# Will this change to a Trainium2 kernel pass its check?

The kernel runs 3 model parts in a row (bertl, olmo1, exaone) on the 8 cores of one Trainium2 chip. It is written with Tile and Bass and kept as a source tree under src/, which a build step joins into one file. The check builds it, runs it in the instruction-level simulator with the race detector on, and compares the outputs with a reference. The source before the change passes.

## The change

~~~diff
--- a/src/schedule.py
+++ b/src/schedule.py
@@ -44,7 +44,6 @@
         o_tables.columns(k)
         b_out.spread(k, ("g_a", "b_a"))
         b_out.residual(k)
-        e_loads.past(k, "k", 0, 2, gate=(k.pe[0], 1))
         bridge(k, 5, 8)
         b_out.add(k, "A")
         b_out.norm(k, "A", A)
@@ -58,8 +57,8 @@
     o_fold.run(k, "q")
     bridge(k, 3, 6)
     o_loads.projections(k, "kv", gate=(k.pe[1], 1))
-    e_loads.past(k, "k", 2, 3)
-    with meeting(k, [*got["A"], *got["B"], t["o_ng"]], sems=4) as m:
+    e_loads.past(k, "k", 0, 3)
+    with meeting(k, [*got["A"], t["o_ng"]], sems=3) as m:
         b_ffn.up(k, "A")
         for i in (0, 2):
             b_ffn.down(k, "A", i, i + 2)
@@ -73,8 +72,7 @@
         o_enter.norm(k)
         b_ffn.down(k, "B", 1, 2)
         o_enter.flip(k)
-        gather(m, 3, t["o_ng"][:], t["o_nt"][:])
-        scatter(m, 2, got["B"], out["B"])
+        gather(m, 2, t["o_ng"][:], t["o_nt"][:])
     o_fold.run(k, "v")
     o_tables.run(k)
     o_enter.residual(k)
@@ -82,29 +80,29 @@
 def olmo1(k):
     t = k.t
     o_loads.gain(k)
-    o_loads.hidden(k, "g", range(6), gate=(k.pe[3], 1))
+    o_loads.hidden(k, "g", range(8), gate=(k.pe[3], 1))
     out, got = ({n: [t[f"o_{x}{n}{h}"] for h in range(2)] for n in "AB"} for x in "sg")
     late = {i: o_attend.Late(k, i) for i in (2, 3)}
-    with meeting(k, [*got["A"], *got["B"], t["o_hgA"]], sems=3) as m:
+    share, late_share = ([t[f"b_{x}{p}"] for p in pieces("B")] for x in "sg")
+    with meeting(k, [*got["A"], *got["B"], t["o_hgA"], *late_share], sems=4) as m:
+        scatter(m, 3, late_share, share)
         o_attend.first(k)
         o_out.project(k, "A")
         scatter(m, 0, got["A"], out["A"])
         o_attend.rest(k)
-        e_keys.run(k, 0, 2)
-        o_attend.second(k)
-        e_keys.run(k, 2, 4)
-        late[2].score()
         o_out.spread(k)
-        o_loads.hidden(k, "g", (6, 7), gate=(k.pe[1], 1))
+        e_keys.run(k, 0, 4)
         o_out.add(k, "A")
         o_out.norm(k, "A")
         o_out.flip(k, "A")
         gather(m, 2, t["o_hgA"][:], t["o_htA"][:])
+        o_attend.second(k)
+        b_close.run(k, "B")
+        late[2].score()
+        e_keys.run(k, 4, 6)
         late[2].turn()
-        b_close.run(k, "B")
-        e_keys.run(k, 4, 6)
+        e_keys.run(k, 6, 8)
         late[2].mix()
-        e_keys.run(k, 6, 8)
         late[3].score()
         o_loads.hidden(k, "u", range(8), gate=(k.pe[0], 1))
         o_loads.down(k, 2, 8)
@@ -116,21 +114,22 @@
         o_out.project(k, "B")
         scatter(m, 1, got["B"], out["B"])
     y0 = {n: k.nc.dram_tensor(f"y0{n}", [8, 128, g.width], BF) for n, g in GROUPS}
-    o_ffn.gates(k, 3, 7)
+    o_ffn.gates(k, 3, 8)
     e_attend.clear(k)
+    o_ffn.ups(k, 0, 2)
     o_out.add(k, "B")
     o_loads.down(k, 0, 2)
     e_loads.queries(k)
     e_loads.past(k, "v", 0, 4)
     with meeting(k, [t["o_hgB"], *y0.values()]) as m:
-        o_ffn.gates(k, 7, 8)
+        o_ffn.ups(k, 2, 3)
         o_out.norm(k, "B")
-        o_ffn.ups(k, 0, 2)
+        o_ffn.ups(k, 3, 5)
         o_out.flip(k, "B")
         gather(m, 0, t["o_hgB"][:], t["o_htB"][:])
         for i, n in enumerate("AB"):
             gather(m, 1 + i, y0[n][:, :, :], t[f"b_y0{n}"][:])
-        o_ffn.ups(k, 2, 8)
+        o_ffn.ups(k, 5, 8)
     store_y0(k, y0)
 def shares_of(k, name):
     return ([[k.t[f"o_d{x}{name}{h}{i}"] for h in range(2)] for i in range(3)] for x in "sg")
@@ -182,30 +181,31 @@
     e_out.add_norm(k, "a", True)
     o_ffn.gate_up(k, "B", 13, 14)
     e_out.flip(k)
-    o_ffn.gate_up(k, "B", 14, 15)
+    o_ffn.gate_up(k, "B", 14, 16)
     e_ffn.run(k)
-    o_ffn.gate_up(k, "B", 15, 16)
     send, recv = shares_of(k, "B")
     with meeting(k, [*sum(recv, []), t["e_parts1"], t["o_allA"], *(t[f"o_allB{i}"] for i in range(3))], sems=8) as m:
+        o_ffn.down(k, "B", 0)
+        scatter(m, 0, recv[0], send[0])
+        send_rows(k, m, 4)
+        store_rows(k, "A")
+        o_ffn.down(k, "B", 1)
+        scatter(m, 1, recv[1], send[1])
         e_out.partial(k, "m", [f"e_wd{i}" for i in range(4)], "e_hid")
         gather_rows(m, 3, t["e_parts1"][:], t["e_part"][:])
-        send_rows(k, m, 4)
-        store_rows(k, "A")
-        o_ffn.down(k, "B", 0)
-        scatter(m, 0, recv[0], send[0])
-        e_out.total(k, "m", "e_parts1")
-        o_ffn.down(k, "B", 1)
-        scatter(m, 1, recv[1], send[1])
-        e_out.add_norm(k, "m", False)
         o_close.run(k, "B", (0,))
+        send_rows(k, m, 5, 0)
+        store_rows(k, "B", 0)
         o_ffn.down(k, "B", 2)
         scatter(m, 2, recv[2], send[2])
+        o_close.run(k, "B", (1,))
+        send_rows(k, m, 6, 1)
+        store_rows(k, "B", 1)
+        e_out.total(k, "m", "e_parts1")
+        e_out.add_norm(k, "m", False)
+        o_close.run(k, "B", (2,))
+        send_rows(k, m, 7, 2)
         for q in range(4):
             k.stores.put(k.outs[2][:, q * 512 : q * 512 + 512], t["e_xb"][32 * q : 32 * q + 16, :])
-        send_rows(k, m, 5, 0)
-        store_rows(k, "B", 0)
-        for i in (1, 2):
-            o_close.run(k, "B", (i,))
-            send_rows(k, m, 5 + i, i)
-            store_rows(k, "B", i)
+        store_rows(k, "B", 2)
 
~~~

## Review

The change moves loads, gathers, scatters and meetings in src/schedule.py. What order does the old schedule give from line 1 to 80?

~~~text
$ cat -n src/schedule.py | sed -n '1,80p'
1	from src.bertl import attend as b_attend, close as b_close, ffn as b_ffn, flip as b_flip, loads as b_loads, out as b_out
2	from src.bertl import plan as b_plan
3	from src.bertl.config import A, B, GROUPS, pieces
4	from src.common import consts
5	from src.common.base import BF
6	from src.common.exchange import gather, gather_rows, meeting, scatter
7	from src.common.first import Stores
8	from src.common.warm import bridge
9	from src.exaone import attend as e_attend, ffn as e_ffn, keys as e_keys, loads as e_loads, out as e_out
10	from src.exaone import plan as e_plan, qkv as e_qkv
11	from src.olmo1 import attend as o_attend, close as o_close, enter as o_enter, ffn as o_ffn, fold as o_fold, loads as o_loads, out as o_out
12	from src.olmo1 import plan as o_plan, qkv as o_qkv, tables as o_tables
13	from src.olmo1.config import PARTS
14	LIFE = ["start", "b_flip", "b_qkv", "b_attend", "b_out", "b_up", "b_down", "b_close", "o_enter", "o_qkv", "o_attend", "o_out", "e_keys"]
15	LIFE += ["o_ffnA", "o_closeA", "e_qkv", "e_attend", "e_flip", "e_mix", "e_out", "e_norm", "e_ffn", "e_close", "o_upB", "o_downB", "o_closeB", "end"]
16	def place(k, arena):
17	    for table in (consts.table("start", "end"), b_plan.table(), o_plan.table(), e_plan.table()):
18	        arena.place(table, LIFE)
19	def run(k):
20	    bertl(k)
21	    olmo1(k)
22	    group_b(k)
23	def bertl(k):
24	    t = k.t
25	    b_loads.first(k)
26	    k.stores = Stores(k)
27	    consts.make(k.nc, t)
28	    b_loads.vectors(k)
29	    o_loads.first(k)
30	    e_loads.first(k)
31	    e_qkv.tables(k)
32	    b_loads.hidden(k, gate=(k.pe[2], 3))
33	    b_loads.own(k)
34	    o_loads.projections(k, "q")
35	    bridge(k, 7, 14)
36	    b_flip.run(k)
37	    out, got = ({n: [t[f"b_{x}{p}"] for p in pieces(n)] for n in "AB"} for x in "sg")
38	    with meeting(k, [*got["A"], *got["B"], t["b_xgA"], t["b_xgB"]], sems=4) as m:
39	        b_attend.run(k)
40	        b_out.project(k, "A")
41	        scatter(m, 0, got["A"], out["A"])
42	        b_out.project(k, "B")
43	        scatter(m, 1, got["B"], out["B"])
44	        o_tables.columns(k)
45	        b_out.spread(k, ("g_a", "b_a"))
46	        b_out.residual(k)
47	        e_loads.past(k, "k", 0, 2, gate=(k.pe[0], 1))
48	        bridge(k, 5, 8)
49	        b_out.add(k, "A")
50	        b_out.norm(k, "A", A)
51	        b_out.add(k, "B")
52	        b_out.flip(k, "A", A)
53	        gather(m, 2, t["b_xgA"][:], t["b_x1tA"][:])
54	        b_out.norm(k, "B", B)
55	        b_out.flip(k, "B", B)
56	        gather(m, 3, t["b_xgB"][:], t["b_x1tB"][:])
57	    b_out.spread(k, ("g_m", "b_m"))
58	    o_fold.run(k, "q")
59	    bridge(k, 3, 6)
60	    o_loads.projections(k, "kv", gate=(k.pe[1], 1))
61	    e_loads.past(k, "k", 2, 3)
62	    with meeting(k, [*got["A"], *got["B"], t["o_ng"]], sems=4) as m:
63	        b_ffn.up(k, "A")
64	        for i in (0, 2):
65	            b_ffn.down(k, "A", i, i + 2)
66	            scatter(m, i // 2, got["A"][i : i + 2], out["A"][i : i + 2])
67	        b_ffn.up(k, "B")
68	        o_fold.run(k, "k")
69	        o_loads.output(k, gate=(k.pe[3], 1))
70	        e_loads.past(k, "k", 3, 4)
71	        b_close.run(k, "A")
72	        b_ffn.down(k, "B", 0, 1)
73	        o_enter.norm(k)
74	        b_ffn.down(k, "B", 1, 2)
75	        o_enter.flip(k)
76	        gather(m, 3, t["o_ng"][:], t["o_nt"][:])
77	        scatter(m, 2, got["B"], out["B"])
78	    o_fold.run(k, "v")
79	    o_tables.run(k)
80	    o_enter.residual(k)
~~~

Lines 14-77 showed one phase list LIFE for placement, and the old group B scatter at line 77 inside the meeting of line 62. Which offsets and phases does src/bertl/plan.py give to the group B shares and to the tiles of the close that the change moves?

~~~text
$ cat -n src/bertl/plan.py | sed -n '1,37p'
1	from src.bertl.config import GROUPS, SPREAD, pieces
2	from src.common.arena import KB
3	from src.common.base import BF, F32, P
4	def table():
5	    rows = [(f"b_x{i}", (99 + 2 * i) * KB, (P, 1024), BF, "start", "b_flip") for i in range(6)]
6	    rows += [(f"b_xt{b}", (111 + 6 * b) * KB, (P, 8, 384), BF, "b_flip", "b_attend") for b in range(2)]
7	    rows += [(f"b_w{n}", (123 + 2 * i) * KB, (P, 8, P), BF, "start", "b_attend") for i, n in enumerate("qkv")]
8	    for b in range(2):
9	        rows += [(f"b_{n}t{b}", 129 * KB + 768 * (2 * i + b), (P, 384), BF, "b_qkv", "b_attend") for i, n in enumerate("qk")]
10	        rows += [(f"b_v{b}", 132 * KB + 768 * b, (P, 3, P), BF, "b_qkv", "b_attend")]
11	        rows += [(f"b_r{b}", 145 * KB + 512 + 768 * b, (P, 384), BF, "b_attend", "b_attend")]
12	        rows += [(f"b_pT{b}", 136 * KB + 512 + 4608 * b, (P, 2, 3, 384), BF, "b_attend", "b_attend")]
13	    rows += [("b_p", 133 * KB + 512, (P, 2, 2, 384), BF, "b_attend", "b_attend"), ("b_sm", 192 * KB + 512, (P, 2, 4), F32, "b_attend", "b_attend"), ("b_inv", 192 * KB + 544, (P, 6, 2), BF, "b_attend", "b_attend")]
14	    rows += [("b_wo", 147 * KB, (P, 1024), BF, "start", "b_out")]
15	    for i, n in enumerate(SPREAD):
16	        rows += [(f"b_{n}A", (183 + i) * KB, (P, 512), BF, "b_attend", "b_close"), (f"b_{n}B", 15 * KB + 512 * i, (P, 256), BF, "b_attend", "o_out")]
17	    rows += [("b_vecA", 3 * KB, (2, 6, 512), BF, "start", "b_close"), ("b_vecB", 12 * KB, (4, 6, 256), BF, "start", "o_out")]
18	    rows += [("b_xo", 189 * KB, (96, 1024), BF, "start", "b_out")]
19	    rows += [(f"b_b{n}", 192 * KB + 32 * i, (P, 4 if n == "up" else 1), F32, "start", "b_down") for i, n in enumerate(("q", "k", "up"))]
20	    rows += [("b_bv", 192 * KB + 256, (P, P), BF, "start", "b_attend")]
21	    rows += [("b_mixT", 199 * KB + 512, (P, 6, P), BF, "b_attend", "b_out")]
22	    rows += [("b_wup", 35 * KB, (P, 8, 512), BF, "start", "b_down"), ("b_wdn", 43 * KB, (P, 4, 1024), BF, "start", "o_enter")]
23	    for n, g in GROUPS:
24	        a = n == "A"
25	        rows += [
26	            (f"b_z{n}", (195 if a else 17) * KB, (P, g.width), F32, "b_out", "b_close" if a else "o_out"),
27	            (f"b_hid{n}", (63 if a else 67) * KB, (P, 4, 8 * g.tok), BF, "b_up", "b_down" if a else "o_enter"),
28	            (f"b_x1{n}", 93 * KB + (0 if a else 1024), (P, g.width), BF, "b_out", "o_out"),
29	            (f"b_st{n}", 98 * KB + (0 if a else 64), (P, 12), F32, "b_out", "o_out"),
30	            (f"b_y0{n}", 204 * KB + (0 if a else 1024), (P, g.width), BF, "b_close", "o_out"),
31	        ]
32	    for n, at, to in (("A", 94 * KB + 512, 51), ("B", 95 * KB + 512, 59)):
33	        width = 512 if n == "A" else 256
34	        rows += [(f"b_x1t{n}", at, (P, width), BF, "b_out", "b_up"), (f"b_xg{n}", to * KB, (P, 8, width), BF, "b_out", "b_down")]
35	    for i, n in enumerate((*pieces("A"), *pieces("B"))):
36	        rows += [(f"b_{x}{n}", (at + 2 * i) * KB, (P, 1024), BF, "b_attend", last) for x, at, last in (("s", 69, "o_enter"), ("g", 81, "o_out" if n in pieces("B") else "b_close"))]
37	    return rows
~~~

Which offsets and phases does src/olmo1/plan.py give to its tiles, so that they can be set against the group B shares?

~~~text
$ cat -n src/olmo1/plan.py | sed -n '1,43p'
1	from src.common.arena import KB
2	from src.common.base import BF, F32, P
3	def table():
4	    rows = [(f"o_raw{n}", at * KB, (P, 16, 256), BF, first, "o_qkv") for n, at, first in (("q", 155, "start"), ("k", 139, "b_up"), ("v", 147, "b_up"))]
5	    rows += [("o_fold", 163 * KB, (P, 4, 256), F32, "b_out", "b_down")]
6	    rows += [(f"o_cs{i}", (9 + i) * KB, (P, 4, P), BF, "start", "o_enter") for i in range(2)]
7	    rows += [("vec_a", 11 * KB, (P, 4, 4), BF, "start", "b_flip"), ("cols", 205 * KB + 512, (P, 16), F32, "b_flip", "b_down")]
8	    rows += [("o_cst", 194 * KB, (P, 2, 512), BF, "o_enter", "o_qkv")]
9	    rows += [("o_n0", 96 * KB, (P, 512), BF, "b_close", "o_enter"), ("o_nt", 97 * KB, (P, 512), BF, "b_close", "o_enter")]
10	    rows += [("o_ng", 175 * KB, (P, 8, 512), BF, "o_enter", "o_qkv")]
11	    rows += [("o_rope", 77 * KB, (P, 4, 2, 256), BF, "o_qkv", "o_attend")]
12	    rows += [(f"o_qk{h}", (188 + 2 * h) * KB, (P, 2, 512), BF, "o_qkv", "o_attend") for h in range(2)]
13	    rows += [("o_v", 192 * KB, (P, 4, 256), BF, "o_qkv", "o_attend")]
14	    rows += [("o_p", 184 * KB, (P, 2, 2, 512), BF, "o_attend", "o_attend"), ("o_pT", 163 * KB, (P, 2, 2, 512), BF, "o_attend", "o_attend")]
15	    rows += [(f"o_mixT{i}", (198 + i) * KB, (P, 2, 256), BF, "o_attend", "o_out") for i in range(2)]
16	    rows += [("o_r", 201 * KB, (P, 2, 256), BF, "o_attend", "o_attend")]
17	    rows += [("o_sm", 205 * KB + 704, (P, 2, 4), F32, "o_attend", "o_attend"), ("o_inv", 205 * KB + 736, (P, 2, 2), BF, "o_attend", "o_attend")]
18	    rows += [("o_st0", 205 * KB + 768, (P, 12), F32, "b_close", "o_enter")]
19	    rows += [("o_wo", 131 * KB, (P, 2, 2048), BF, "b_out", "o_out")]
20	    for n, x, at in (("A", "s", (123, 127)), ("A", "g", (107, 111)), ("B", "s", (147, 151)), ("B", "g", (99, 103))):
21	        rows += [(f"o_{x}{n}{h}", at[h] * KB, (P, 2048), BF, "o_attend", "o_out") for h in range(2)]
22	    rows += [(f"o_wg{i}", (35 + 4 * i) * KB, (P, 2, 1024), BF, "o_qkv", "o_upB") for i in range(8)]
23	    rows += [(f"o_wu{i}", (67 + 4 * i) * KB, (P, 2, 1024), BF, "o_ffnA", "o_upB") for i in range(8)]
24	    rows += [(f"o_wd{j}", (99 + 4 * j) * KB, (P, 2048), BF, "o_ffnA", "o_downB") for j in range(8)]
25	    rows += [("o_gm", 183 * KB, (P, 512), BF, "o_attend", "o_out"), ("o_vec", 200 * KB, (4, 512), BF, "o_qkv", "o_out"), ("o_hid", 131 * KB, (P, 8, 256), BF, "o_ffnA", "o_downB")]
26	    rows += [("o_u", 196 * KB, (P, 512), F32, "o_out", "e_keys")]
27	    rows += [("o_sgA", 163 * KB, (P, 8, 256), BF, "o_ffnA", "o_ffnA")]
28	    rows += [("o_sg", 163 * KB, (P, 2, 256), BF, "o_closeA", "o_upB")]
29	    for i, n in enumerate("AB"):
30	        rows += [
31	            (f"o_yd{n}", (202 + i) * KB, (P, 512), BF, "o_enter", "o_out"),
32	            (f"o_x1{n}", (175 + 2 * i) * KB, (P, 512), F32, "o_out", "o_close" + n),
33	            (f"o_h2{n}", (179 + i) * KB, (P, 512), BF, "o_out", "o_ffnA"),
34	            (f"o_ht{n}", (181 + i) * KB, (P, 512), BF, "o_out", "o_ffnA"),
35	            (f"o_hg{n}", (184 if i else 167) * KB, (P, 8, 512), BF, "e_keys" if i else "o_out", "o_upB" if i else "o_ffnA"),
36	            (f"o_st{n}", 205 * KB + 832 + 64 * i, (P, 12), F32, "o_out", "o_out"),
37	        ]
38	    rows += [("o_y1A", 164 * KB, (P, 512), BF, "o_closeA", "end"), ("o_allA", 51 * KB, (P, 8, 512), BF, "o_downB", "end")]
39	    for i in range(3):
40	        rows += [(f"o_allB{i}", (59 + 8 * i) * KB, (P, 8, 512), BF, "o_downB", "end"), (f"o_y1B{i}", (83 + i) * KB, (P, 512), BF, "o_downB", "end")]
41	        for n, first, last in (("A", "o_ffnA", "o_closeA"), ("B", "o_downB", "o_closeB")):
42	            rows += [(f"o_d{x}{n}{h}{i}", (base + 4 * h + (0, 2, 3)[i]) * KB, (P, 512 if i else 1024), BF, first, last) for x, base in (("s", 135), ("g", 143)) for h in range(2)]
43	    return rows
~~~

The plans place o_rope at 77 KB, in the bytes of the group B sends. The hazards are sends overwritten and PSUM banks reused early. Which banks and tiles do the second and late attention steps in src/olmo1/attend.py hold across the calls that the change reorders?

~~~text
$ cat -n src/olmo1/attend.py | sed -n '81,159p'
81	        kept.up(nc.scalar.copy(t["o_r"][:], ro))
82	        end(ends, made, t["o_ng"], *(t[f"o_raw{n}"] for n in "qkv"), t["swap"], bank[3])
83	        end(ends, mixed, t["o_qk0"], t["o_qk1"], t["o_v"], t["o_p"], t["o_pT"], t["o_inv"], t["ident"], t["causal"])
84	        end(ends, soft.exped, *bank[0:2], t["o_sm"])
85	        end(ends, soft.copied, bank[4])
86	        end(ends, soft.recip, t["o_sm"])
87	        end(ends, kept, bank[2])
88	        end(ends, turned, t["o_rope"], t["o_cst"])
89	        end(ends, scaled, t["o_mixT0"], t["o_r"], bank[6])
90	def rest(k):
91	    t, made = k.t, k.pe[3]
92	    with k.section("o_rest") as ends:
93	        made.up(qkv.project(k, 1, 1, k.bank[5]))
94	        for v in range(2):
95	            ins = qkv.values(k, 1, v, k.bank[7])
96	        made.up(ins)
97	        end(ends, made, t["o_ng"], *(t[f"o_raw{n}"] for n in "qkv"), k.bank[5], k.bank[7])
98	def second(k):
99	    nc, t, bank = k.nc, k.t, k.bank
100	    made, raw, turned = k.pe[3], k.ac[3], k.ve[4]
101	    with k.section("o_second") as ends:
102	        for h in range(2):
103	            qkv.keep(k, bank[3 + 2 * h], h, raw)
104	            after(nc.tensor, raw)
105	            made.up(qkv.swap(k, bank[3 + 2 * h], h))
106	        raw.up(nc.scalar.copy(t["o_v"][:, 2:4, :], bank[7][:].rearrange("p (t c) -> p t c", t=2)))
107	        for h in range(2):
108	            nc.vector.wait_ge(raw.sem, 2 + 2 * h)
109	            if h:
110	                after(nc.vector, turned)
111	            qkv.turn(k, 1, h, bank[3 + 2 * h], h, turned, (made.sem, 1 + h))
112	        end(ends, made, t["swap"])
113	        end(ends, raw, t["o_v"], bank[7])
114	        end(ends, turned, t["o_rope"], t["o_cst"], t["o_qk0"], t["o_qk1"], bank[3], bank[5])
115	class Late:
116	    def __init__(self, k, i):
117	        self.k, self.i = k, i
118	        self.a, self.b, self.to = ((3, 5, 4), (3, 5, 7))[i - 2]
119	        scores = [k.bank[j][:, 0 : (i + 1) * P].unsqueeze(1) for j in (self.a, self.b)]
120	        self.soft = Softmax(k, lambda u: (i + 1) * P, lambda u: scores, [k.bank[self.to]], k.t["o_p"], k.t["o_sm"], k.t["o_inv"][:, i - 2 : i - 1, :])
121	        self.po, self.ro = (k.bank[j][:].rearrange("p (h c) -> p h c", h=2) for j in (6, 2))
122	    def score(self):
123	        k, t, soft = self.k, self.k.t, self.soft
124	        with k.section(f"o_score{self.i}") as ends:
125	            score(k, soft, 0, self.i)
126	            soft.best(0)
127	            soft.expo(0)
128	            soft.inverse(0)
129	            end(ends, soft.scored, t["o_qk0"], t["o_qk1"], t["ident"], t["causal"])
130	            end(ends, soft.exped, k.bank[self.a], k.bank[self.b], t["o_p"], t["o_sm"])
131	            end(ends, soft.recip, t["o_sm"], t["o_inv"])
132	    def turn(self):
133	        k, t, soft = self.k, self.k.t, self.soft
134	        with k.section(f"o_turn{self.i}") as ends:
135	            soft.turn(0, wait=False)
136	            copy(k, soft, 0, self.i)
137	            end(ends, soft.flipped, t["o_p"], t["ident"])
138	            end(ends, soft.copied, t["o_pT"], k.bank[self.to])
139	    def mix(self):
140	        k, t, nc = self.k, self.k.t, self.k.nc
141	        mixed, kept, scaled = k.pe[2], k.ac[1], k.ve[3]
142	        last = self.i == 3
143	        with k.section(f"o_mix{self.i}") as ends:
144	            if last:
145	                for h in range(2):
146	                    for u in range(2):
147	                        ins = nc.tensor.matmul(self.ro[:, h, u * P : (u + 1) * P], t["o_inv"][:, u, h : h + 1].to_broadcast([P, P]), t["ident"][:], start=True, stop=True, skip_group_check=True)
148	                mixed.up(ins)
149	                nc.scalar.wait_ge(mixed.sem, 1)
150	                kept.up(nc.scalar.copy(t["o_r"][:], self.ro))
151	                end(ends, kept, k.bank[2])
152	                end(ends, mixed, t["o_inv"], t["ident"])
153	            mix(k, None, 0, self.i, self.po, mixed)
154	            end(ends, mixed, t["o_v"], t["o_pT"], k.bank[6])
155	            if last:
156	                nc.vector.wait_ge(kept.sem, 1)
157	                nc.vector.wait_ge(mixed.sem, 2)
158	                scale(k, 1, self.po, scaled)
159	                end(ends, scaled, t["o_mixT1"], t["o_r"], k.bank[6])
~~~

Which banks, which tiles and which transposes does src/exaone/keys.py use for each index from 0 to 7?

~~~text
$ cat -n src/exaone/keys.py | sed -n '1,22p'
1	from src.common.base import BF, P
2	from src.common.order import end
3	def run(k, lo, hi, by_act=False):
4	    nc, t = k.nc, k.t
5	    flipped, by_ve, by_ac, freed = k.pe[0], k.ve[0], k.ac[0], {}
6	    banks = [k.bank[i] for i in (1, 2, 4, 0)]
7	    with k.section(f"e_keys{lo}") as ends:
8	        for u in range(lo, hi):
9	            bank = banks[u % 4][:].bitcast(BF)
10	            if u >= lo + 4:
11	                nc.tensor.wait_ge(*freed[u - 4])
12	            for i in range(8):
13	                src = t[f"e_kp{u // 2}"][:, 2 * (u % 2) + i // 4, 2 * (i % 4) : 2 * (i % 4) + 2, :].rearrange("p c e -> p (c e)")
14	                ins = nc.tensor.transpose(bank[:, i * P : (i + 1) * P], src, t["ident"][:])
15	            made = flipped.up(ins)
16	            out = t[f"e_kT{u // 2}"][:, 2 * (u % 2) : 2 * (u % 2) + 2, :].rearrange("p b s -> p (b s)")
17	            engine, copy, by = (nc.scalar, nc.scalar.copy, by_ac) if by_act or u % 2 else (nc.vector, nc.vector.tensor_copy, by_ve)
18	            engine.wait_ge(flipped.sem, made)
19	            freed[u] = by.sem, by.up(copy(out, bank))
20	            end(ends, by, t[f"e_kT{u // 2}"], banks[u % 4])
21	            end(ends, flipped, t[f"e_kp{u // 2}"])
22	        end(ends, flipped, t["ident"])
~~~

Which banks and tiles do project, spread, add, norm and flip in src/olmo1/out.py use?

~~~text
$ cat -n src/olmo1/out.py | sed -n '1,41p'
1	from src.common import rows, shares, vectors
2	from src.common.order import after, end
3	from src.olmo1.config import EPS, G
4	BANKS = {"A": (0, 1, 2, 5), "B": (6, 4, 7, 5)}
5	def project(k, name):
6	    t, jobs, mix = k.t, [], k.t[f"o_mixT{'AB'.index(name)}"]
7	    for h in range(2):
8	        xs = [mix[:, i, h * 128 : h * 128 + 128] for i in range(2)]
9	        jobs += [(t[f"o_s{name}{h}"], slice(c, c + 512), xs, [t["o_wo"][:, i, c : c + 512] for i in range(2)]) for c in range(0, 2048, 512)]
10	    banks = [k.bank[i] for i in ((0, 1, 2, 4) if name == "A" else (3, 4, 5, 7))]
11	    shares.make(k, f"o_project{name}", jobs, (mix, t["o_wo"]), banks)
12	def add(k, name):
13	    nc, t, made = k.nc, k.t, k.pe[1]
14	    bank, got = k.bank[BANKS[name][0]], [t[f"o_g{name}{h}"] for h in range(2)]
15	    with k.section(f"o_add{name}") as ends:
16	        nc.tensor.matmul(bank[:], t["ident"][:], t[f"o_yd{name}"][:], start=True, stop=False, skip_group_check=True)
17	        made.up(shares.add(k, bank, G.tok, range(4), G.width, got, begun=True)[1])
18	        end(ends, made, bank, t["ident"], t["sel16"], t[f"o_yd{name}"], *got)
19	def spread(k):
20	    vectors.spread(k, "o_spread", [(k.t["o_gm"], k.t["o_vec"], k.t["o_vec"][:], G.parts)], (7,))
21	def norm(k, name):
22	    nc, t = k.nc, k.t
23	    ve, kept = k.ve[3], k.ac[3]
24	    bank, sbank = (k.bank[i] for i in BANKS[name][:2])
25	    x1, h2, tmp = (t[f"o_{n}{name}"] for n in ("x1", "h2", "st"))
26	    with k.section(f"o_norm{name}") as ends:
27	        mean, rstd = rows.stats(k, bank[:], G, tmp[:], sbank, EPS)
28	        rows.apply(k, h2[:], bank[:], mean, rstd, t["o_gm"][:], None, t["o_u"][:])
29	        after(nc.scalar, ve)
30	        kept.up(nc.scalar.copy(x1[:], bank[:]))
31	        end(ends, ve, h2, tmp, sbank, t["o_u"], t["o_gm"], t["eps6"])
32	        end(ends, kept, x1, bank)
33	        end(ends, k.pe[3], t["mean4"])
34	        end(ends, k.po[2], t["half"])
35	def flip(k, name):
36	    t, ve = k.t, k.ve[3]
37	    flips, out = [k.bank[i] for i in BANKS[name][2:]], t[f"o_ht{name}"]
38	    with k.section(f"o_flip{name}") as ends:
39	        rows.flip(k, out, t[f"o_h2{name}"][:], flips, 512, step=4)
40	        end(ends, ve, out, *flips)
41	        end(ends, k.pe[3], t[f"o_h2{name}"], t["ident"])
~~~

Two hazards sharpen: bank 7 and bank 5, filled by rest (attend.py 90-97) and read by second (98-114), now have spread and flip A between; and the group B sends at 77-81 KB meet o_rope at 77 KB. Where is o_rope written, and by which step?

~~~text
$ grep -rnE 'o_rope|b_s\{|"b_s|o_cst' src
src/olmo1/tables.py:11:    cst = t["o_cst"]
src/olmo1/plan.py:8:    rows += [("o_cst", 194 * KB, (P, 2, 512), BF, "o_enter", "o_qkv")]
src/olmo1/plan.py:11:    rows += [("o_rope", 77 * KB, (P, 4, 2, 256), BF, "o_qkv", "o_attend")]
src/olmo1/attend.py:88:        end(ends, turned, t["o_rope"], t["o_cst"])
src/olmo1/attend.py:114:        end(ends, turned, t["o_rope"], t["o_cst"], t["o_qk0"], t["o_qk1"], bank[3], bank[5])
src/olmo1/qkv.py:19:        count.up(k.nc.scalar.activation(k.t["o_rope"][:, ring, i, :], bank[:, 256 * i : 256 * i + 256], ACT.Copy, scale=scale))
src/olmo1/qkv.py:21:    return k.nc.tensor.matmul(bank[:], k.t["swap"][:], k.t["o_rope"][:, ring, :, :].rearrange("p n c -> p (n c)"), start=True, stop=True)
src/olmo1/qkv.py:24:    cos, sin = (t["o_cst"][:, i, 256 * g : 256 * g + 256].unsqueeze(1).to_broadcast([P, 2, 256]) for i in (0, 1))
src/olmo1/qkv.py:25:    a, b = t["o_rope"][:, 2, :, :], t["o_rope"][:, 3, :, :]
src/olmo1/qkv.py:26:    count.up(nc.vector.tensor_tensor(a, t["o_rope"][:, ring, :, :], cos, ALU.mult))
src/bertl/plan.py:13:    rows += [("b_p", 133 * KB + 512, (P, 2, 2, 384), BF, "b_attend", "b_attend"), ("b_sm", 192 * KB + 512, (P, 2, 4), F32, "b_attend", "b_attend"), ("b_inv", 192 * KB + 544, (P, 6, 2), BF, "b_attend", "b_attend")]
src/bertl/plan.py:29:            (f"b_st{n}", 98 * KB + (0 if a else 64), (P, 12), F32, "b_out", "o_out"),
src/bertl/ffn.py:26:        jobs += [(t[f"b_s{p}"], slice(c, c + 512), xs, [t["b_wdn"][:, j, c : c + 512] for j in range(4)]) for c in (0, 512)]
src/bertl/attend.py:19:    soft = Softmax(k, lambda u: 384, lambda u: [b[:, 0:384].unsqueeze(1) for b in bank[1 + u % 2 * 2 : 3 + u % 2 * 2]], [bank[0], bank[7]], t["b_p"], t["b_sm"], t["b_inv"], by_act=(1, 3))
src/bertl/attend.py:147:        end(ends, soft.exped, bank[3], bank[4], t["b_sm"])
src/bertl/attend.py:148:        end(ends, soft.recip, t["b_sm"])
src/bertl/out.py:19:        jobs += [(t[f"b_s{p}"], slice(c, c + 512), [x], [t["b_wo"][:, c : c + 512]]) for c in (0, 512)]
src/bertl/out.py:29:    vectors.spread(k, "b_spread" + names[0], jobs, (4, 5))
~~~

Does spread in src/common/vectors.py really write the bank of its last argument, and over how many columns?

~~~text
$ cat -n src/common/vectors.py | sed -n '1,17p'
1	from src.common.order import end
2	SEL = {2: "sel2", 4: "sel4"}
3	def add(k, bank, rows, parts, width):
4	    return k.nc.tensor.matmul(bank[:, 0:width], k.t[SEL[parts]][:], rows, start=False, stop=False, skip_group_check=True)
5	def spread(k, name, jobs, banks):
6	    nc, made, done = k.nc, k.pe[2], k.ac[2]
7	    with k.section(name) as ends:
8	        for i, (dst, src, rows, parts) in enumerate(jobs):
9	            bank, width = k.bank[banks[i % len(banks)]], dst.shape[1]
10	            if i >= len(banks):
11	                nc.tensor.wait_ge(done.sem, i - len(banks) + 1)
12	            made.up(nc.tensor.matmul(bank[:, 0:width], k.t[SEL[parts]][:], rows, start=True, stop=True))
13	            nc.scalar.wait_ge(made.sem, i + 1)
14	            done.up(nc.scalar.copy(dst[:], bank[:, 0:width]))
15	            end(ends, done, dst)
16	            end(ends, made, src, k.t[SEL[parts]])
17	        end(ends, done, *(k.bank[b] for b in banks[: len(jobs)]))
~~~

What do keep, swap, values, project and turn in src/olmo1/qkv.py read and write, and does keep read back the banks that rest filled?

~~~text
$ cat -n src/olmo1/qkv.py | sed -n '1,30p'
1	from src.common.base import ACT, ALU, P
2	from src.olmo1.config import SCALE
3	TILES = [(4 * q + b, b * 128 + q * 64) for b in range(4) for q in range(2)]
4	def project(k, g, h, bank):
5	    for i, n in enumerate("qk"):
6	        for j, (kt, at) in enumerate(TILES):
7	            w, x = k.t[f"o_raw{n}"][:, kt, 128 * h : 128 * h + 128], k.t["o_ng"][:, :, at + 32 * g : at + 32 * g + 32]
8	            ins = k.nc.tensor.matmul(bank[:, 256 * i : 256 * i + 256], w, x, start=not i and not j, stop=j == 7, skip_group_check=True)
9	    return ins
10	def values(k, g, v, bank):
11	    for j, (kt, at) in enumerate(TILES):
12	        for r in range(4):
13	            x = k.t["o_ng"][:, 4 * v + r, at + 32 * g : at + 32 * g + 32]
14	            to = bank[32 * r : 32 * r + 32, v * 256 : v * 256 + 256]
15	            ins = k.nc.tensor.matmul(to, x, k.t["o_rawv"][:, kt, :], start=not v and not j, stop=j == 7, skip_group_check=True)
16	    return ins
17	def keep(k, bank, ring, count):
18	    for i, scale in enumerate((SCALE, 1.0)):
19	        count.up(k.nc.scalar.activation(k.t["o_rope"][:, ring, i, :], bank[:, 256 * i : 256 * i + 256], ACT.Copy, scale=scale))
20	def swap(k, bank, ring):
21	    return k.nc.tensor.matmul(bank[:], k.t["swap"][:], k.t["o_rope"][:, ring, :, :].rearrange("p n c -> p (n c)"), start=True, stop=True)
22	def turn(k, g, h, bank, ring, count, swapped):
23	    nc, t = k.nc, k.t
24	    cos, sin = (t["o_cst"][:, i, 256 * g : 256 * g + 256].unsqueeze(1).to_broadcast([P, 2, 256]) for i in (0, 1))
25	    a, b = t["o_rope"][:, 2, :, :], t["o_rope"][:, 3, :, :]
26	    count.up(nc.vector.tensor_tensor(a, t["o_rope"][:, ring, :, :], cos, ALU.mult))
27	    nc.vector.wait_ge(*swapped)
28	    count.up(nc.vector.tensor_tensor(b, bank[:].rearrange("p (n c) -> p n c", n=2), sin, ALU.mult))
29	    nc.vector.wait_ge(count.sem, count.n)
30	    return count.up(nc.vector.tensor_tensor(t[f"o_qk{h}"][:, :, 256 * g : 256 * g + 256], a, b, ALU.add))
~~~

qkv.py 17-19 showed that keep reads the bank it is given, in second banks 3 and 5 (attend.py 103); vectors.py 9-14 rewrites bank 7 with o_gm before second. o_rope is written from qkv.py 19 on, after the late scatter. Does flip in src/common/rows.py also write bank 5, and in which format?

~~~text
$ cat -n src/common/rows.py | sed -n '1,54p'
1	from dataclasses import dataclass
2	from src.common.base import ALU
3	from src.common.consts import EPS
4	from src.common.order import after
5	@dataclass(frozen=True)
6	class Group:
7	    tok: int
8	    parts: int
9	    width: int
10	    @property
11	    def mean(self):
12	        return f"mean{self.parts}"
13	def stats(k, z, g, tmp, bank, eps):
14	    nc, t, ve, pe, po = k.nc, k.t, k.ve[3], k.pe[3], k.po[2]
15	    st, mv, m, r, sq = tmp[:, 0:6], tmp[:, 6:8], tmp[:, 8:10], tmp[:, 10:11], tmp[:, 11:12]
16	    ve.up(nc.vector.bn_stats(st, z))
17	    after(nc.vector, ve)
18	    ve.up(nc.vector.bn_aggr(mv, st))
19	    after(nc.vector, ve)
20	    ve.up(nc.vector.scalar_tensor_tensor(mv[:, 1:2], mv[:, 0:1], mv[:, 0:1], mv[:, 1:2], ALU.mult, ALU.add))
21	    after(nc.tensor, ve)
22	    pe.up(nc.tensor.matmul(bank[:, 0:2], t[g.mean][:], mv, start=True, stop=True))
23	    after(nc.vector, pe)
24	    ve.up(nc.vector.tensor_tensor(m, bank[:, 0:2], t[eps][:], ALU.add))
25	    after(nc.vector, ve)
26	    ve.up(nc.vector.tensor_tensor(sq, m[:, 0:1], m[:, 0:1], ALU.mult))
27	    after(nc.vector, ve)
28	    ve.up(nc.vector.tensor_scalar(r, m[:, 1:2], sq, EPS[eps], ALU.subtract, ALU.max))
29	    after(nc.gpsimd, ve)
30	    po.up(nc.gpsimd.tensor_tensor(r, r, t["half"][:], ALU.pow))
31	    return m[:, 0:1], r
32	def apply(k, out, z, mean, rstd, gain, bias, scratch):
33	    nc, ve = k.nc, k.ve[3]
34	    ve.up(nc.vector.scalar_tensor_tensor(scratch, z, mean, gain, ALU.subtract, ALU.mult))
35	    after(nc.vector, ve)
36	    after(nc.vector, k.po[2])
37	    if bias is None:
38	        ve.up(nc.vector.tensor_scalar(out, scratch, rstd, None, ALU.mult))
39	    else:
40	        ve.up(nc.vector.scalar_tensor_tensor(out, scratch, rstd, bias, ALU.mult, ALU.add))
41	def flip(k, out, src, banks, width, step=1):
42	    nc, t, ve, pe = k.nc, k.t, k.ve[3], k.pe[3]
43	    n = width // len(banks)
44	    after(nc.tensor, ve)
45	    for i, bank in enumerate(banks):
46	        to = bank[:].bitcast(src.dtype)
47	        for j in range(n // 128):
48	            b = i * n // 128 + j
49	            block = src[:, b::step] if step > 1 else src[:, b * 128 : b * 128 + 128]
50	            ins = nc.tensor.transpose(to[:, j * 128 : j * 128 + 128], block, t["ident"][:])
51	        pe.up(ins)
52	    for i, bank in enumerate(banks):
53	        nc.vector.wait_ge(pe.sem, pe.n - len(banks) + 1 + i)
54	        ve.up(nc.vector.tensor_copy(out[:, i * n : i * n + n], bank[:].bitcast(src.dtype)[:, 0:n]))
~~~

rows.py 41-54 writes bf16 blocks into bank 5 for flip A. What does the check report for the changed kernel, with banks 5 and 7 rewritten before second?

## Verdict

1. The change moves o_attend.second behind o_out.spread, norm and flip A, moves the late group B scatter into the olmo1 meeting, regroups key loads, and reorders the last meeting.
2. rest (olmo1/attend.py 93-97) leaves the second group's q and k of head 1 in bank 5 and its values in bank 7. second reads them (103, 106). Before, key transposes of indexes 0 and 1 alone stood between, on banks 1 and 2 (keys.py 6, 9).
3. Now o_out.spread writes 512 columns of o_gm into bank 7 (out.py 20, vectors.py 12), and flip A writes bf16 blocks into bank 5 (out.py 4, 37; rows.py 46-50). Sections order these accesses, so no race is likely, but no wait keeps the contents. second copies o_gm into o_v and the partly overwritten bank 5 into o_rope. Both banks stay written and in the same tensors, and the values are likely finite.
4. Late scatter: group B sends at 77-81 KB share bytes with o_rope (bertl/plan.py 36, olmo1/plan.py 11); its first writer is keep (qkv.py 19), behind the scatter in program order. This is likely ordered by Tile.
5. Step 3 weighs most: late attention gives wrong olmo1 outputs.

Forecast: wrong values.

## The check

~~~text
tile_stack_bertl_olmo1_exaone.py: 41 modules, 1773 lines
Relative error of output 0 in the simulator: 3.572e-03
Relative error of output 1 in the simulator: 4.558e-01
Relative error of output 2 in the simulator: 9.200e-03
E   AssertionError: relative error 4.558167e-01 > 2e-2 in output 1
E   assert 0.45581666729865833 < 0.02
1 failed
~~~

## Finding the cause

The check showed relative error 4.558e-01 in output 1 and 9.200e-03 or less in outputs 0 and 2, which fits step 3. At which lines of the changed src/schedule.py do rest, spread, flip A, second and the late steps stand?

~~~text
$ cat -n src/schedule.py | sed -n '80,118p'
80	def olmo1(k):
81	    t = k.t
82	    o_loads.gain(k)
83	    o_loads.hidden(k, "g", range(8), gate=(k.pe[3], 1))
84	    out, got = ({n: [t[f"o_{x}{n}{h}"] for h in range(2)] for n in "AB"} for x in "sg")
85	    late = {i: o_attend.Late(k, i) for i in (2, 3)}
86	    share, late_share = ([t[f"b_{x}{p}"] for p in pieces("B")] for x in "sg")
87	    with meeting(k, [*got["A"], *got["B"], t["o_hgA"], *late_share], sems=4) as m:
88	        scatter(m, 3, late_share, share)
89	        o_attend.first(k)
90	        o_out.project(k, "A")
91	        scatter(m, 0, got["A"], out["A"])
92	        o_attend.rest(k)
93	        o_out.spread(k)
94	        e_keys.run(k, 0, 4)
95	        o_out.add(k, "A")
96	        o_out.norm(k, "A")
97	        o_out.flip(k, "A")
98	        gather(m, 2, t["o_hgA"][:], t["o_htA"][:])
99	        o_attend.second(k)
100	        b_close.run(k, "B")
101	        late[2].score()
102	        e_keys.run(k, 4, 6)
103	        late[2].turn()
104	        e_keys.run(k, 6, 8)
105	        late[2].mix()
106	        late[3].score()
107	        o_loads.hidden(k, "u", range(8), gate=(k.pe[0], 1))
108	        o_loads.down(k, 2, 8)
109	        o_ffn.gates(k, 0, 1)
110	        late[3].turn()
111	        o_ffn.gates(k, 1, 2)
112	        late[3].mix()
113	        o_ffn.gates(k, 2, 3)
114	        o_out.project(k, "B")
115	        scatter(m, 1, got["B"], out["B"])
116	    y0 = {n: k.nc.dram_tensor(f"y0{n}", [8, 128, g.width], BF) for n, g in GROUPS}
117	    o_ffn.gates(k, 3, 8)
118	    e_attend.clear(k)
~~~

Lines 92-99 answer the question: second stands at line 99, behind spread at line 93 and flip A at line 97. The late steps that read its results start at line 101. Does output 1 come within 2e-2 once second runs directly behind rest?

The check names output 1, relative error 4.558e-01 against 2e-2. At src/schedule.py line 92, o_attend.rest leaves the second group's q and k of head 1 in bank 5 and its values in bank 7 (src/olmo1/attend.py 93-95). o_attend.second reads them (lines 103 and 106). The change put second at line 99. Before it, o_out.spread at line 93 writes o_gm into bank 7 (src/olmo1/out.py 20, src/common/vectors.py 12), and o_out.flip at line 97 writes bf16 blocks into bank 5 (out.py 4 and 37, src/common/rows.py 46-50). The section order keeps these accesses in turn but not the contents, so second copies o_gm into o_v and the partly overwritten bank 5 into o_rope. The late attention steps at lines 101-112 then compute from them.

~~~diff
--- a/src/schedule.py
+++ b/src/schedule.py
@@ -90,13 +90,13 @@
         o_out.project(k, "A")
         scatter(m, 0, got["A"], out["A"])
         o_attend.rest(k)
+        o_attend.second(k)
         o_out.spread(k)
         e_keys.run(k, 0, 4)
         o_out.add(k, "A")
         o_out.norm(k, "A")
         o_out.flip(k, "A")
         gather(m, 2, t["o_hgA"][:], t["o_htA"][:])
-        o_attend.second(k)
         b_close.run(k, "B")
         late[2].score()
         e_keys.run(k, 4, 6)
~~~

The check likely passes: second reads banks 3, 5 and 7 as first and rest left them, and output 1 falls under 2e-2, likely to a few 1e-3. Outputs 0 and 2 likely stay near 3.6e-03 and 9.2e-03. The late scatter and the reordered last meeting stay as the change has them.

~~~text
tile_stack_bertl_olmo1_exaone.py: 41 modules, 1773 lines
Relative error of output 0 in the simulator: 3.572e-03
Relative error of output 1 in the simulator: 6.363e-03
Relative error of output 2 in the simulator: 9.200e-03
1 passed
~~~

The fix was run again with one part left out at a time (lines of the changed kernel):
- src/schedule.py:93: needed; without it: E   concourse.bass_interp.WorkerFailure: Worker process crashed during simulation: 1 (exit code 1), 3 (exit code 1), 4 (exit code 1), 5 (exit code 1), 6 (exit code 1), 8 (exit code 1)
- src/schedule.py:99: needed; without it: E   AssertionError: relative error 4.752960e-01 > 2e-2 in output 1

## Why

In src/olmo1/attend.py, rest leaves q and k of head 1 for the second token group in PSUM bank 5 and that group's values in bank 7, and second reads both. The change put o_out.spread, which writes o_gm into bank 7, and flip A, which writes bf16 blocks into bank 5, between these two steps. Output 1 then had a relative error of 4.558e-01. With second directly behind rest in src/schedule.py, it fell to 6.363e-03 and the check passed. The runs do not separate bank 5 from bank 7, since that move took second ahead of both writers.

In these runs output 1 failed with spread and flip A between rest and second, and held in the source before the change and in the passing version, where second stood ahead of both.

Read before the verdict: src/schedule.py:1-80, src/bertl/plan.py:1-37, src/olmo1/plan.py:1-43, src/olmo1/attend.py:81-159, src/exaone/keys.py:1-22, src/olmo1/out.py:1-41, src/common/vectors.py:1-17, src/olmo1/qkv.py:1-30, src/common/rows.py:1-54.
